# Will this change to a Trainium2 kernel pass its check?

The kernel runs 3 model parts in a row (qformer, siglip, santa) on the 8 cores of one Trainium2 chip. It is written with Tile and Bass and kept as a source tree under src/, which a build step joins into one file. The check builds it, runs it in the instruction-level simulator with the race detector on, and compares the outputs with a reference. The source before the change passes.

## The change

~~~diff
--- a/src/common/matmul.py
+++ b/src/common/matmul.py
@@ -37,6 +37,20 @@
     for _ in range(n):
         ins = kit.pe.matmul(kit.f32(bank), kit.consts.zeros[:, :128], kit.consts.zeros[:, :], start=True, stop=True)
     return s.mark("pe", ins)
+PAUSE = 400
+def pace(s, rounds, bank):
+    kit = s.kit
+    if s.count.get("pe"):
+        s.wait("pe", ("pe", s.count["pe"]))
+    kit.pe.nop(cycle_cnt=1)
+    for k in range(rounds):
+        ins = kit.pe.matmul(kit.f32(bank), kit.consts.zeros[:, :128], kit.consts.zeros[:, :], start=True, stop=True)
+        if k < rounds - 1:
+            kit.pe.nop(cycle_cnt=PAUSE)
+    paced = s.mark("pe", ins)
+    s.banks([paced], bank)
+    s.keep([paced], kit.consts.zeros)
+    return paced
 def affine_col(s, engine, out, in_, gain, bias, after=()):
     if engine == "act":
         return s.op("act", after, s.kit.act.activation, out, in_, ACT.Identity, bias=bias, scale=gain)
--- a/src/qformer/layer.py
+++ b/src/qformer/layer.py
@@ -1,5 +1,5 @@
 from src.common.exchange import gather, scatter
-from src.common.matmul import preload, warm
+from src.common.matmul import pace, preload, warm
 from src.common.order import section
 from src.qformer import close, cross, fold, mlp, scalars, selfattn, source
 from src.siglip import config as after
@@ -14,6 +14,7 @@
             s.wait(engine, biased)
         warm(s, 2, 7)
         turned = selfattn.turn(s, plan)
+        warm(s, 2, 7)
         scores, v_0, v_1 = selfattn.project(s, plan, turned)
         evacs = [source.turn(s, plan, 0, 2, "act")]
         exps, v_1 = selfattn.soften(s, plan, scores, v_1)
@@ -62,6 +63,9 @@
         picked = close.pick(s, plan, plan.all1)
         s.keep(picked, plan.mixT)
         s.rest(plan.all1)
+        s.wait("pe", picked[0])
+        s.banks([warm(s, 3, 5)], 5)
+        s.rest(kit.consts.zeros)
     with section(kit, "first_close") as s:
         paired = source.pair_weights(s, plan)
         projected = close.project(s, plan, FIRST, plan.mixT, plan.w_o)
@@ -82,6 +86,8 @@
         s.banks([normed[2], normed[5]], *FIRST)
         s.rest(plan.mixT, plan.xn, plan.w_o, plan.w_ck, plan.w_cv, plan.w_2, plan.memT, plan.cols_source)
         s.rest(plan.cols_a, *plan.stats.tensors, kit.consts.eye, kit.consts.power, kit.consts.ones)
+        s.banks([warm(s, 2, 5)], 5)
+        s.rest(kit.consts.zeros)
     stream.batch("vec2", gate)
     wires.swap("keys b", source.swap(plan, "keys b"))
 SCORES = (4, 5, 6, 7, 0, 1)
@@ -114,13 +120,16 @@
         gate = s.gate(scored[1])
         exps = [cross.exponentials(s, plan, 1, SCORES, ())]
         first = cross.turn(s, plan, 0, 2, cross.spread(s, plan, 0, ()))
+        warm(s, 3, 4)
         tops = cross.peaks(s, plan, 2, SCORES, scored)
         turned = [first("act")]
         exps.append(cross.exponentials(s, plan, 2, SCORES, [tops]))
         second = cross.turn(s, plan, 1, 3, cross.spread(s, plan, 1, exps[0]))
         turned.append(second("dve"))
+        warm(s, 4, 4)
         marks = [cross.mix(s, plan, CROSS_MIX, h, turned[h]) for h in range(2)]
         third = cross.turn(s, plan, 2, 4, cross.spread(s, plan, 2, exps[1]))
+        warm(s, 1, 7)
         turned.append(third("dve"))
         marks.append(cross.mix(s, plan, CROSS_MIX, 2, turned[2]))
         mixed = selfattn.finish_mix(s, CROSS_MIX, marks, plan.cols_cross[:, 2:4], plan.mix2)
@@ -128,7 +137,7 @@
         s.keep(mixed, plan.mix2)
         s.banks([mixed[0]], 5)
         s.banks([mixed[1]], 6)
-        s.banks([exps[1][1]], 0, 1, 7)
+        s.banks([exps[1][1], marks[2]], 0, 1, 7)
         s.banks([turned[0]], 2)
         s.banks([turned[1]], 3)
         s.banks([turned[2]], 4)
@@ -141,12 +150,17 @@
 def feed_forward(kit, plan, wires, stream, pack):
     consts, rows, sums, banks = kit.consts, (0, 1), (4, 7), (5, 6, 0, 1, 2, 3)
     with section(kit, "second_start") as s:
+        warm(s, 2, 3)
         close.residual_turned(s, rows, plan.b_co, plan.x1T)
+        warm(s, 2, 3)
         pack.turn(s, 2)
         mlp.start(s, plan, sums)
         s.wait("pe", scalars.second_norm(s, plan, 3))
-        warmed = warm(s, 7, 3)
+        warm(s, 2, 3)
+        pace(s, 6, 3)
         picked = close.pick(s, plan, plan.all2)
+        s.wait("pe", picked[0])
+        warmed = warm(s, 3, 3)
         gate = s.gate(picked[0])
         s.keep(picked, plan.mixT, plan.all2)
         s.banks([warmed], *rows, *sums, 3)
@@ -173,6 +187,7 @@
         s.rest(plan.x2T, plan.mixT, plan.xn, plan.w_up, plan.w_down, plan.hid)
         s.rest(pack.cols, plan.cols_c, *plan.stats.tensors, consts.eye, consts.power, consts.eye4, consts.zeros, consts.spill)
         s.banks([hid[5]], 2)
+        pace(s, 7, 5)
     stream.batch("w_o a of siglip", gate)
     wires.post("parts", [scatter(plan.parts[:, :], plan.part[:, :], "R (S r) n -> S (R r) n")])
 def hand_over(kit, plan, wires, stream):
@@ -181,6 +196,7 @@
         summed, rows = fold.rows(s, plan, (5, 6))
         gate = s.gate(summed[0])
         s.keep(summed[1:], plan.parts)
+        pace(s, 13, 1)
         done = fold.hand_over(s, plan, 0, after.EPS, rows)
         s.keep(rows, plan.y0)
         s.keep([done], plan.xn0T)
--- a/src/santa/attention.py
+++ b/src/santa/attention.py
@@ -1,4 +1,4 @@
-from src.common.matmul import chain, copy, flips
+from src.common.matmul import chain, copy, flips, warm
 from src.common.softmax import expo, inverse, peak, share
 from src.santa import config as c
 LAST = slice(0, c.KEYS - 256)
@@ -50,6 +50,7 @@
     turned = kit.bf16(7)[:, : 3 * 192].rearrange("p (j n) -> p j n", j=3)
     parts = ((0, slice(0, 128)), (1, slice(0, 64)))
     at = [kit.f32((5, 6)[n])[rows, : c.KEYS] for n, rows in parts]
+    warm(s, 3, 0)
     tops = [peak(s, soft, slice(n, n + 1), at[n], [scored[n]], rows) for n, rows in parts]
     exps = [expo(s, soft, n, plan.p[rows, n, :], at[n], [tops[n]], rows=rows) for n, rows in parts]
     for n, rows in parts:
@@ -59,6 +60,7 @@
         cols = slice(128 * n, 128 * n + rows.stop)
         moves = [(turned[:, j, cols], p[:, j:256:2]) for j in range(2)]
         flipped = flips(s, [*moves, (turned[LAST, 2, cols], p[:, 256 : c.KEYS])], [shared])
+    warm(s, 2, 0)
     first = copy(s, "dve", plan.pT[:, 0:2, :], turned[:, 0:2, :], [flipped])
     last = copy(s, "act", plan.pT[LAST, 2, :], turned[LAST, 2, :], [flipped, first])
     out = kit.f32(0)[:, : 12 * 16]
--- a/src/santa/layer.py
+++ b/src/santa/layer.py
@@ -1,5 +1,5 @@
 from src.common.exchange import gather, scatter
-from src.common.matmul import warm
+from src.common.matmul import pace, warm
 from src.common.order import section
 from src.santa import attention, close, project
 from src.santa.plan import distances
@@ -12,7 +12,7 @@
         distances(s, plan)
         turned = attention.turn_keys(s, plan, (2, 3, 4, 5), (0, 1, 6, 7))
         keys = attention.keep_keys(s, plan, turned, "act")
-        warm(s, 6, 3)
+        pace(s, 8, 3)
         project.start(s, plan)
         arrived = project.arrive(s, plan, received, columns)
         sent = project.project(s, plan, arrived, joined)
@@ -26,8 +26,9 @@
 def attend(kit, plan, wires):
     with section(kit, "santa_attention") as s:
         attention.start_scores(s, plan)
-        warm(s, 3, 0)
+        pace(s, 5, 0)
         *ready, values = attention.spread(s, plan)
+        warm(s, 2, 0)
         scored = attention.scores(s, plan, ready)
         exps, last, mixed = attention.attend(s, plan, scored, values)
         s.keep([mixed], plan.mix)
@@ -40,7 +41,8 @@
 def finish(kit, plan, wires, x):
     with section(kit, "santa_close") as s:
         close.residual(s, plan, x)
-        warm(s, 6, 2)
+        warm(s, 2, 2)
+        pace(s, 6, 2)
         done = close.project(s, plan)
         s.keep([done], plan.y2)
         s.banks([done], 1, 2)
--- a/src/schedule.py
+++ b/src/schedule.py
@@ -40,6 +40,7 @@
         qformer.cross_start(kit, one, wires)
         qformer.cross_attention(kit, one, wires, stream)
         qformer.feed_forward(kit, one, wires, stream, two.pack)
+        siglip.prepare(kit, two)
         qformer.hand_over(kit, one, wires, stream)
         wires.close()
         wires = Exchange(kit, two.posts(one))
--- a/src/siglip/attention.py
+++ b/src/siglip/attention.py
@@ -1,15 +1,15 @@
-from src.common.matmul import add_col, affine_col, chain, copy, flips
+from src.common.matmul import add_col, affine_col, chain, copy, flips, warm
 from src.common.softmax import expo, inverse, peak, share
 from src.siglip import config as c
 DIMS = slice(0, c.HEAD)
 UNITS = [(h, i) for h in range(c.HEADS) for i in range(2)]
-def arrive(s, plan, received, columns_done):
+def arrive(s, plan, received):
     grouped = received[:, :, :].rearrange("p R (k t r) -> p k t R r", k=c.TILES, t=2)
     marks = []
     for t in range(c.TILES):
         out = plan.hT[:, t, :].rearrange("p (t R r) -> p t R r", t=2, r=16)
         cols = plan.norm_a[:, 0, t : t + 1], plan.norm_a[:, 1, t : t + 1]
-        marks.append(affine_col(s, ("dve", "act")[t % 2], out, grouped[:, t, :, :, :], *cols, [columns_done]))
+        marks.append(affine_col(s, ("dve", "act")[t % 2], out, grouped[:, t, :, :, :], *cols))
     return marks
 def project(s, plan, arrived):
     kit, pack = s.kit, plan.pack
@@ -49,6 +49,8 @@
         done = inverse(s, soft, slice(n, n + 1), [exps[n]])
         shared = share(s, "dve", soft, n, p[:, n, :], [done])
         tiles = kit.bf16((1, 2, 5, 6)[n])[:, 0:256].rearrange("p (k n) -> p k n", k=2)
+        if n != 2:
+            warm(s, 1 if n else 2, (1, 2, 5, 6)[n])
         flipped = flips(s, [(tiles[:, kt, :], p[:, n, kt * 128 : (kt + 1) * 128]) for kt in range(2)], [shared])
         if n == 3:
             s.wait("pe", pad, v_out)
--- a/src/siglip/close.py
+++ b/src/siglip/close.py
@@ -8,8 +8,9 @@
     return copy(s, "dve", plan.x[:, :], all_y0[:, ds(s.kit.half["dve"], 1), :].squeeze(1))
 def first(s, plan, bank):
     return chain(s, s.kit.f32(bank)[:, 0:128], [(s.kit.consts.zeros[:, :128], plan.all_a[:, 7, :])])
-def residual(s, plan, banks, picked):
+def residual(s, plan, banks, picked, fill):
     rows.start(s, banks, s.kit.consts.ones, plan.b_o)
+    fill()
     rows.add(s, banks, s.kit.consts.eye, plan.x, [picked], cols=[CHUNKS[i % 2] for i in range(3)])
 def project(s, plan, banks):
     mix = [plan.all_a[:, r, :] for r in range(8)] + [plan.all_b[:, :]]
--- a/src/siglip/layer.py
+++ b/src/siglip/layer.py
@@ -1,15 +1,18 @@
 from src.common.exchange import gather, scatter
-from src.common.matmul import preload, warm
+from src.common.matmul import pace, preload, warm
 from src.common.order import section
 from src.santa import attention as keys_ahead
 from src.santa import config as after
 from src.siglip import attention, close, fold, mlp
 from src.siglip import config as c
+def prepare(kit, plan):
+    with section(kit, "siglip_scalars") as s:
+        s.op("pool", (), kit.pool.tensor_copy, plan.norm_a[:, :, :], plan.norm_a16[:, :, :])
+        s.rest(plan.norm_a, plan.norm_a16)
 def attend(kit, plan, wires, stream, received):
     with section(kit, "siglip_attention") as s:
-        columns = s.op("pool", (), kit.pool.tensor_copy, plan.norm_a[:, :, :], plan.norm_a16[:, :, :])
-        warm(s, 12, 0)
-        arrived = attention.arrive(s, plan, received, columns)
+        pace(s, 13, 0)
+        arrived = attention.arrive(s, plan, received)
         gate = s.gate(arrived[0])
         q_out, k_out, v_done, scored = attention.project(s, plan, arrived)
         turned, exps, mixed = attention.attend(s, plan, scored, v_done)
@@ -23,7 +26,7 @@
         s.banks([exps[3]], 7, 0)
         s.keep(arrived[-2:], received)
         s.rest(plan.hT, plan.w_q, plan.w_k, plan.w_v, plan.q, plan.k, plan.v, plan.p, plan.pT)
-        s.rest(plan.norm_a, plan.norm_a16, plan.pack.cols, *plan.soft.tensors)
+        s.rest(plan.norm_a, plan.pack.cols, *plan.soft.tensors)
         s.rest(kit.consts.eye, kit.consts.zeros, kit.consts.spill)
     stream.batch("w_up of siglip", gate)
     thin = scatter(plan.all_b[:, :], plan.mix_b[:, :, :], "R i S n -> S (R i) n")
@@ -32,9 +35,11 @@
     rows, sums, banks = (5, 6, 7), (3, 4, 2), (6, 7, 0, 1, 5)
     with section(kit, "siglip_start") as s:
         picked = close.pick(s, plan, all_y0)
-        close.residual(s, plan, rows, picked)
+        warm(s, 2, 0)
+        close.residual(s, plan, rows, picked, lambda: warm(s, 2, 0))
         mlp.start(s, plan, sums)
-        warm(s, 7, 0)
+        warm(s, 2, 0)
+        pace(s, 5, 0)
         arrived = close.first(s, plan, 0)
         gate = s.gate(arrived)
         s.banks([arrived], *rows, *sums, 0)
@@ -64,9 +69,11 @@
 def hand_over(kit, plan, wires, stream, next_plan):
     with section(kit, "siglip_fold") as s:
         turned = keys_ahead.turn_keys(s, next_plan, (0, 1), (6, 7))
+        pace(s, 5, 0)
         summed, rows = fold.rows(s, plan, (3, 4, 2))
         gate = s.gate(summed[0])
         s.keep(summed[2:], plan.parts)
+        pace(s, 11, 1)
         keys = keys_ahead.keep_keys(s, next_plan, turned, "act")
         done = fold.hand_over(s, plan, 5, after.EPS, rows)
         s.keep([done], plan.xn3T)
~~~

## Review

The diff adds pace to src/common/matmul.py and calls s.wait, s.mark, s.banks and s.keep from it, while many warm calls drop their returned mark. From the first hunk: what does warm return, and how do chain and flips take their waits?

~~~text
$ cat -n src/common/matmul.py | sed -n '1,75p'
1	from concourse import mybir
2	ALU = mybir.AluOpType
3	ACT = mybir.ActivationFunctionType
4	def chain(s, out, pairs, after=(), start=True, stop=True, each=None):
5	    s.wait("pe", *after)
6	    last = len(pairs) - 1
7	    for i, (lhs_t, rhs) in enumerate(pairs):
8	        if each:
9	            s.wait("pe", each[i])
10	        ins = s.kit.pe.matmul(out, lhs_t, rhs, start=start and i == 0, stop=stop and i == last)
11	    return s.mark("pe", ins)
12	def flips(s, moves, after=(), base=0):
13	    s.wait("pe", *after)
14	    for out, in_ in moves:
15	        rows = slice(base, base + in_.shape[0])
16	        ins = s.kit.pe.transpose(out, in_, s.kit.consts.eye[rows, rows])
17	    return s.mark("pe", ins)
18	def columns(s, bank, pieces, out):
19	    kit = s.kit
20	    for col, first, row in pieces:
21	        spot = kit.f32(bank)[first : first + row.shape[1], col : col + 1]
22	        ins = kit.pe.matmul(spot, row, kit.consts.ones[:, 0:1], start=True, stop=True)
23	    made = s.mark("pe", ins)
24	    return copy(s, "dve", out[:, :], kit.f32(bank)[:, : out.shape[1]], [made])
25	def add_col(s, engine, out, in_, col, after=(), scale=None):
26	    if engine == "act":
27	        return s.op("act", after, s.kit.act.activation, out, in_, ACT.Identity, bias=col)
28	    call = s.engines[engine].tensor_scalar
29	    if scale is None:
30	        return s.op(engine, after, call, out, in_, col, None, ALU.add)
31	    return s.op(engine, after, call, out, in_, col, scale, ALU.add, ALU.mult)
32	def preload(s, func, after=()):
33	    spill = s.kit.consts.spill[:, :]
34	    return s.op("act", after, s.kit.act.activation, spill, s.kit.consts.zeros[:, 0:1], func)
35	def warm(s, n, bank):
36	    kit = s.kit
37	    for _ in range(n):
38	        ins = kit.pe.matmul(kit.f32(bank), kit.consts.zeros[:, :128], kit.consts.zeros[:, :], start=True, stop=True)
39	    return s.mark("pe", ins)
40	def affine_col(s, engine, out, in_, gain, bias, after=()):
41	    if engine == "act":
42	        return s.op("act", after, s.kit.act.activation, out, in_, ACT.Identity, bias=bias, scale=gain)
43	    return s.op(engine, after, s.engines[engine].tensor_scalar, out, in_, gain, bias, ALU.mult, ALU.add)
44	def copy(s, engine, out, in_, after=(), scale=None):
45	    if scale is not None and engine != "act":
46	        return s.op(engine, after, s.engines[engine].tensor_scalar, out, in_, scale, None, ALU.mult)
47	    if engine == "act":
48	        return s.op("act", after, s.kit.act.activation, out, in_, ACT.Copy, scale=1.0 if scale is None else scale)
49	    return s.op(engine, after, s.engines[engine].tensor_copy, out, in_)
~~~

warm writes a whole f32 bank from consts.zeros and returns a mark on pe; flips waits on pe only for its after marks, chain for its after marks and, where each is given, for each[i] before each matmul. matmul.py shows no definition of section. From the import in the layer.py hunks, src/common/order.py is opened: what do wait, mark, keep, banks, rest and gate record, and what happens on leaving a section?

~~~text
$ cat -n src/common/order.py | sed -n '1,80p'
1	from contextlib import contextmanager
2	ENGINES = ("pe", "act", "dve", "pool")
3	RING = 8
4	VECTORS = 4
5	class Lines:
6	    def __init__(self, tc):
7	        names = [*ENGINES, *(f"load{k}" for k in range(RING)), *(f"vec{k}" for k in range(VECTORS))]
8	        self.semaphores = {name: tc.alloc_semaphore(name) for name in names}
9	        self.gate, self.opened = tc.alloc_semaphore("gate"), 0
10	def whole(tensor):
11	    return tensor[tuple(slice(None) for _ in tensor.shape)]
12	class Section:
13	    def __init__(self, kit, lines, done):
14	        self.kit, self.lines, self.done = kit, lines, done
15	        self.count, self.reached = {}, {}
16	        self.engines = {"pe": kit.pe, "act": kit.act, "dve": kit.dve, "pool": kit.pool, "sp": kit.sp}
17	    def mark(self, line, ins, by=1):
18	        ins.then_inc(self.lines[line], by)
19	        self.count[line] = self.count.get(line, 0) + by
20	        return line, self.count[line]
21	    def wait(self, engine, *marks):
22	        for mark in marks:
23	            line, n = mark
24	            if self.reached.get((engine, line), 0) < n:
25	                self.engines[engine].wait_ge(self.lines[line], n)
26	                self.reached[engine, line] = n
27	    def op(self, engine, after, call, *args, **kwargs):
28	        self.wait(engine, *after)
29	        return self.mark(engine, call(*args, **kwargs))
30	    def gate(self, *marks):
31	        self.wait("pool", *marks)
32	        lines = self.kit.lines
33	        self.kit.pool.nop().then_inc(lines.gate, 1)
34	        lines.opened += 1
35	        return lines.opened
36	    def keep(self, marks, *tensors):
37	        for line, n in marks:
38	            self.done.setdefault((self.lines[line], n), []).extend(whole(t) for t in tensors)
39	    def rest(self, *tensors):
40	        self.keep([*self.count.items()], *tensors)
41	    def banks(self, marks, *numbers):
42	        self.keep(marks, *(self.kit.arena.banks[k] for k in numbers))
43	@contextmanager
44	def section(kit, name):
45	    done = {}
46	    with kit.tc.tile_critical(name=name, done=done):
47	        s = Section(kit, kit.lines.semaphores, done)
48	        yield s
49	        s.rest()
~~~

Leaving a section calls rest with no tensors; done maps a pair of semaphore and count to tensors, and Section.count restarts at zero each time, while the Lines semaphores are shared. Whether a later section waits for the right count is decided by tile_critical. Where does the library define it and handle its done map?

~~~text
$ grep -rnE 'tile_critical|critical_done|\bdone\b' lib/concourse
(library or docs, not printed)
~~~

The grep pointed to lib/concourse/tile_rust.pyi, where line 849 begins tile_critical and line 854 takes done. From that line: what does the definition show of entry waits, release of tensors named in done, tensors not named, and semaphore resets between sections?

~~~text
$ cat -n lib/concourse/tile_rust.pyi | sed -n '849,925p'
(library or docs, not printed)
~~~

The definition there is a bare signature and did not show entry waits, release of named tensors, unnamed tensors or semaphore resets. The words for done= should stand in the documentation. Which lines of docs describe tile_critical and its done marks?

~~~text
$ grep -rnE 'done=|tile_critical.*(wait|semaphore|done|body|order|engine)' docs
(library or docs, not printed)
~~~

The grep pointed to docs/trainium-docs/programming-models/02-tile.md lines 118 to 160: inside a body Tile puts no waits among the instructions, and counts in done run from the section's entry. From that part: how must a body order its own accesses, and what does a mark in done promise?

~~~text
$ cat -n docs/trainium-docs/programming-models/02-tile.md | sed -n '116,172p'
(library or docs, not printed)
~~~

For a section with done=, 02-tile.md said: the kernel orders the instructions of a body against each other, Tile holds a body instruction back until prior work on its operands is over, and listed values must be true. The hazards are banks overwritten by unwaited warm or pace, marks before the last warm, unlisted zeros, and pool blocking in siglip.prepare. From the diff's cross hunk: which marks cover banks 4 and 7 and zeros?

~~~text
$ cat -n src/qformer/layer.py | sed -n '87,166p'
87	SCORES = (4, 5, 6, 7, 0, 1)
88	CROSS_MIX = (5, 6)
89	def cross_start(kit, plan, wires):
90	    with section(kit, "cross_start") as s:
91	        asked = cross.queries(s, plan, 2, ())
92	        third = source.turn_back(s, plan, 3)
93	        scored = cross.scores(s, plan, SCORES, (0, 1), [asked[1]])
94	        evacs = [source.values(s, plan, 0, 0, "act"), source.values(s, plan, 2, 1, "dve")]
95	        tops = [cross.peaks(s, plan, h, SCORES, scored[2 * h : 2 * h + 2]) for h in range(2)]
96	        exps = cross.exponentials(s, plan, 0, SCORES, tops[:1])
97	        out = [evac() for evac in evacs]
98	        s.keep([*out, third], plan.cv)
99	        s.banks(out[:1], 0)
100	        s.banks(out[1:], 1)
101	        s.banks([asked[1]], 2)
102	        s.banks([third], 3)
103	        s.banks(exps[1:], 4, 5)
104	        s.banks(tops[1:], 6, 7)
105	        s.keep([asked[1]], plan.cq_a, plan.cq_b)
106	        s.keep(exps, plan.cp, plan.soft.sm)
107	        s.keep([exps[1], tops[1]], plan.soft.nb)
108	        s.rest(plan.x1T, plan.w_cq, plan.cols_cross, plan.ck_a, plan.v_2, plan.w_cv, plan.memT, kit.consts.eye)
109	    wires.swap("values", source.swap(plan, "values"))
110	    return exps
111	def cross_attention(kit, plan, wires, stream):
112	    with section(kit, "cross_attention") as s:
113	        scored = cross.scores(s, plan, SCORES, (2,), ())
114	        gate = s.gate(scored[1])
115	        exps = [cross.exponentials(s, plan, 1, SCORES, ())]
116	        first = cross.turn(s, plan, 0, 2, cross.spread(s, plan, 0, ()))
117	        tops = cross.peaks(s, plan, 2, SCORES, scored)
118	        turned = [first("act")]
119	        exps.append(cross.exponentials(s, plan, 2, SCORES, [tops]))
120	        second = cross.turn(s, plan, 1, 3, cross.spread(s, plan, 1, exps[0]))
121	        turned.append(second("dve"))
122	        marks = [cross.mix(s, plan, CROSS_MIX, h, turned[h]) for h in range(2)]
123	        third = cross.turn(s, plan, 2, 4, cross.spread(s, plan, 2, exps[1]))
124	        turned.append(third("dve"))
125	        marks.append(cross.mix(s, plan, CROSS_MIX, 2, turned[2]))
126	        mixed = selfattn.finish_mix(s, CROSS_MIX, marks, plan.cols_cross[:, 2:4], plan.mix2)
127	        preload(s, kit.ACT.Gelu_apprx_tanh)
128	        s.keep(mixed, plan.mix2)
129	        s.banks([mixed[0]], 5)
130	        s.banks([mixed[1]], 6)
131	        s.banks([exps[1][1]], 0, 1, 7)
132	        s.banks([turned[0]], 2)
133	        s.banks([turned[1]], 3)
134	        s.banks([turned[2]], 4)
135	        s.keep([scored[1]], plan.cq_b, plan.ck_b)
136	        s.keep([marks[2]], plan.cv, plan.cpT)
137	        s.rest(plan.cp, plan.cols_cross)
138	        s.rest(*plan.soft.tensors, kit.consts.eye, kit.consts.zeros, kit.consts.spill)
139	    stream.batch("w_up", gate)
140	    wires.post("mix2", [gather(plan.all2[:, :, :], plan.mix2[:, :], ROWS)])
141	def feed_forward(kit, plan, wires, stream, pack):
142	    consts, rows, sums, banks = kit.consts, (0, 1), (4, 7), (5, 6, 0, 1, 2, 3)
143	    with section(kit, "second_start") as s:
144	        close.residual_turned(s, rows, plan.b_co, plan.x1T)
145	        pack.turn(s, 2)
146	        mlp.start(s, plan, sums)
147	        s.wait("pe", scalars.second_norm(s, plan, 3))
148	        warmed = warm(s, 7, 3)
149	        picked = close.pick(s, plan, plan.all2)
150	        gate = s.gate(picked[0])
151	        s.keep(picked, plan.mixT, plan.all2)
152	        s.banks([warmed], *rows, *sums, 3)
153	        s.rest(plan.x1T, plan.b_co, plan.b_down, consts.ones, consts.eye, consts.ones4, consts.zeros)
154	    stream.batch("w_v of siglip", gate)
155	    with section(kit, "feed_forward") as s:
156	        projected = close.project(s, plan, rows, plan.mixT, plan.w_co)
157	        gate = s.gate(projected[1])
158	        s.keep(projected, plan.w_co)
159	        normed = close.norm(s, plan, rows, (2, 3), projected, plan.x2T, plan.cols_c, lambda: warm(s, 10, 5))
160	        hid = [mlp.up(s, plan, pack, 0, banks[0], normed), mlp.up(s, plan, pack, 1, banks[1])]
161	        mlp.residual(s, plan, sums)
162	        for m in range(2, 6):
163	            hid.append(mlp.up(s, plan, pack, m, banks[m]))
164	            mlp.down(s, plan, m - 2, sums, hid[m - 2])
165	        mlp.down(s, plan, 4, sums, hid[4])
166	        summed = mlp.down(s, plan, 5, sums, hid[5])
~~~

cross_attention rests zeros and keeps bank 4 under turned[2], after both warm runs there; bank 7 gains marks[2], later on PE than the warm. cross_start keeps banks 4 and 5 under exps[1:]. From the diff's hunk in siglip's attend: which readers use banks 1, 2 and 6, and has PE waited for them before each warm?

~~~text
$ cat -n src/siglip/attention.py | sed -n '5,80p'
5	UNITS = [(h, i) for h in range(c.HEADS) for i in range(2)]
6	def arrive(s, plan, received, columns_done):
7	    grouped = received[:, :, :].rearrange("p R (k t r) -> p k t R r", k=c.TILES, t=2)
8	    marks = []
9	    for t in range(c.TILES):
10	        out = plan.hT[:, t, :].rearrange("p (t R r) -> p t R r", t=2, r=16)
11	        cols = plan.norm_a[:, 0, t : t + 1], plan.norm_a[:, 1, t : t + 1]
12	        marks.append(affine_col(s, ("dve", "act")[t % 2], out, grouped[:, t, :, :, :], *cols, [columns_done]))
13	    return marks
14	def project(s, plan, arrived):
15	    kit, pack = s.kit, plan.pack
16	    head = lambda h: slice(h * c.HEAD, (h + 1) * c.HEAD)
17	    pairs = lambda w, h: [(w[:, t, head(h)], plan.hT[:, t, :]) for t in range(c.TILES)]
18	    q, k, v = kit.f32(1)[DIMS, :], [kit.f32(b)[DIMS, 0:256] for b in (2, 4)], kit.f32(3)
19	    for h in range(c.HEADS):
20	        q_done = chain(s, q[:, h * 256 : (h + 1) * 256], pairs(plan.w_q, h), each=None if h else arrived)
21	    for h in range(c.HEADS):
22	        at = q[:, h * 256 : (h + 1) * 256]
23	        q_out = add_col(s, "dve", plan.q[:, h, :], at, pack.col("b_q", h, DIMS), [q_done], c.SCALE)
24	    k_out = []
25	    for h, engine in enumerate(("act", "dve")):
26	        done = chain(s, k[h], pairs(plan.w_k, h))
27	        k_out.append(add_col(s, engine, plan.k[:, h, :], k[h], pack.col("b_k", h, DIMS), [done]))
28	    rows = lambda i: [(plan.hT[:, t, i * 128 : (i + 1) * 128], plan.w_v[:, t, :]) for t in range(c.TILES)]
29	    chain(s, v[:, 0 : c.COLS], rows(0))
30	    scored = score(s, plan, q_out, k_out)
31	    v_done = chain(s, v[:, c.COLS : 2 * c.COLS], rows(1))
32	    return q_out, k_out, v_done, scored
33	def score(s, plan, q_out, k_out):
34	    units = []
35	    for (h, i), bank in zip(UNITS, (5, 6, 7, 0)):
36	        out, q = s.kit.f32(bank)[:, 0:256], plan.q[:, h, i * 128 : (i + 1) * 128]
37	        units.append((out, chain(s, out, [(q, plan.k[:, h, :])], [q_out, k_out[h]])))
38	    return units
39	def attend(s, plan, scored, v_done):
40	    kit, soft, p = s.kit, plan.soft, plan.p
41	    pad = s.op("pool", (), kit.pool.memset, plan.v[:, :, c.HEAD : 2 * c.HEAD], 0.0)
42	    tops = [peak(s, soft, slice(n, n + 1), out, [mark]) for n, (out, mark) in enumerate(scored)]
43	    exps = [expo(s, soft, n, p[:, n, :], out, [tops[n]]) for n, (out, _) in enumerate(scored)]
44	    heads = plan.v[:, :, :].rearrange("p i (g d) -> p i g d", g=3)[:, :, 0::2, :]
45	    v_out = copy(s, "act", heads, kit.f32(3)[:, : 2 * c.COLS].rearrange("p (i h d) -> p i h d", i=2, h=2), [v_done])
46	    turned, wide, thin = [], kit.f32(4)[:, 0:256], kit.f32(3)[: c.THIN, 0:256]
47	    pairs = lambda h, cols: [(plan.v[:, kt, cols], plan.pT[:, h, kt, :]) for kt in range(2)]
48	    for n, (h, i) in enumerate(UNITS):
49	        done = inverse(s, soft, slice(n, n + 1), [exps[n]])
50	        shared = share(s, "dve", soft, n, p[:, n, :], [done])
51	        tiles = kit.bf16((1, 2, 5, 6)[n])[:, 0:256].rearrange("p (k n) -> p k n", k=2)
52	        flipped = flips(s, [(tiles[:, kt, :], p[:, n, kt * 128 : (kt + 1) * 128]) for kt in range(2)], [shared])
53	        if n == 3:
54	            s.wait("pe", pad, v_out)
55	            chain(s, wide, pairs(0, slice(0, 128)), turned[0:2], stop=False)
56	        turned.append(copy(s, "act" if n % 2 else "dve", plan.pT[:, h, :, i * 128 : (i + 1) * 128], tiles, [flipped]))
57	    chain(s, wide, pairs(1, slice(c.HEAD, c.HEAD + 128)), turned[2:4], start=False)
58	    mixed = chain(s, thin, pairs(1, slice(c.HEAD + 128, 3 * c.HEAD)))
59	    return turned, exps, mixed
60	def send_copies(s, plan, mixed):
61	    kit, pack, rows = s.kit, plan.pack, slice(0, c.THIN)
62	    pair = lambda t, n: t[:n, 0:2, :].rearrange("p i n -> p (i n)")
63	    a = add_col(s, "dve", pair(plan.mix_a, 128), kit.f32(4)[:, 0:256], pack.col("b_v", 0), [mixed])
64	    b = add_col(s, "act", pair(plan.mix_b, c.THIN), kit.f32(3)[rows, 0:256], pack.col("b_v", 1, rows), [mixed])
65	    marks = []
66	    for tensor, first, n in ((plan.mix_a, a, 128), (plan.mix_b, b, c.THIN)):
67	        rest = tensor[:, 2:8, :].rearrange("p (c i) n -> p c (i n)", i=2)
68	        marks.append(copy(s, "dve", rest, pair(tensor, n).unsqueeze(1).to_broadcast([n, 3, 256]), [first]))
69	    return (a, b), marks
~~~

In siglip's attend the warm banks 1 and 2 were read by q_out and k_out, which score waits for on PE; bank 6 was read by exps[1], ahead of the flips at n of 1. That closes banks 1, 2 and 6. From the diff's schedule.py hunk: what stands before and after siglip.prepare, and where are the vectors loaded?

~~~text
$ cat -n src/schedule.py | sed -n '1,75p'
1	from concourse import mybir
2	from concourse.bass import ds
3	from src.common.arena import Arena
4	from src.common.consts import Consts
5	from src.common.exchange import Exchange
6	from src.common.kit import Kit
7	from src.common.matmul import preload
8	from src.common.order import section
9	from src.common.stream import Stream, small
10	from src.qformer import layer as qformer
11	from src.qformer.loads import early_vectors
12	from src.qformer.loads import late_vectors as qformer_vectors
13	from src.qformer.loads import source as qformer_source
14	from src.qformer.plan import Plan as QformerPlan
15	from src.santa import layer as santa
16	from src.santa.loads import late_vectors as santa_vectors
17	from src.santa.loads import source as santa_source
18	from src.santa.plan import Plan as SantaPlan
19	from src.santa.plan import constants as santa_constants
20	from src.siglip import layer as siglip
21	from src.siglip.loads import late_vectors as siglip_vectors
22	from src.siglip.loads import source as siglip_source
23	from src.siglip.plan import Plan as SiglipPlan
24	def run(tc, ins, outs):
25	    with tc.nc.sbuf_tensor("slab", [128, Arena.total()], mybir.dt.uint8):
26	        kit = Kit(tc, ins, outs, tc.nc.sbuf_base - Arena.total())
27	        kit.consts = Consts(kit)
28	        one = QformerPlan(kit)
29	        two = SiglipPlan(kit, one.end)
30	        three = SantaPlan(kit, two.end)
31	        loads = [*qformer_source(kit, one), *siglip_source(kit, two), *santa_source(kit, three)]
32	        vectors = [*qformer_vectors(kit, one, two.pack), *siglip_vectors(kit, two), *santa_vectors(kit, three)]
33	        stream = Stream(kit, between(loads, vectors, "w_co"))
34	        wires = Exchange(kit, one.posts())
35	        start(kit, one, two, three)
36	        stream.batch("w_o", flight=4)
37	        qformer.self_attention(kit, one, wires)
38	        qformer.source_keys(kit, one, wires, stream)
39	        qformer.first_close(kit, one, wires, stream)
40	        qformer.cross_start(kit, one, wires)
41	        qformer.cross_attention(kit, one, wires, stream)
42	        qformer.feed_forward(kit, one, wires, stream, two.pack)
43	        qformer.hand_over(kit, one, wires, stream)
44	        wires.close()
45	        wires = Exchange(kit, two.posts(one))
46	        qformer.rows_out(kit, one, wires)
47	        siglip.attend(kit, two, wires, stream, one.all_xn0T)
48	        siglip.feed_forward(kit, two, wires, stream, one.all_y0)
49	        qformer.output(kit, one)
50	        siglip.hand_over(kit, two, wires, stream, three)
51	        wires.close()
52	        wires = Exchange(kit, three.posts(two))
53	        siglip.rows_out(kit, two, wires)
54	        santa.columns(kit, three, wires, two.all_xn3T)
55	        santa.attend(kit, three, wires)
56	        siglip.output(kit, two)
57	        santa.finish(kit, three, wires, two.x2_cols)
58	        wires.close()
59	        santa.output(kit, three)
60	def between(loads, vectors, name):
61	    at = [load[0] for load in loads].index(name) + 1
62	    return [*loads[:at], ("vec2", None, vectors), *loads[at:]]
63	def start(kit, one, two, three):
64	    with section(kit, "start") as s:
65	        zeros = kit.consts.fill(s)
66	        kit.read_half("dve")
67	        read = s.op("dve", (), kit.dve.memset, three.own32[:, ds(kit.half["dve"], 1)], 0.0)
68	        for line, loads in zip(("vec0", "vec3"), early_vectors(kit, one)):
69	            small(s, line, "act", loads)
70	        built = kit.consts.build(s)
71	        s.keep([preload(s, kit.ACT.Exp, [zeros])], kit.consts.spill)
72	        two.pack.clear(s)
73	        blank = s.op("pool", [built], kit.pool.memset, three.all_y2[:, :, :], 0.0)
74	        s.keep([blank], three.all_y2)
75	        s.wait("pool", read)
~~~

The diff puts siglip.prepare between feed_forward and hand_over, lines 42 and 43 of schedule.py before the change; line 62 puts the vectors under vec2, which the first_close hunk shows batched, though whether norm_a16 belongs there is open. From the diff's siglip.prepare hunk: where are norm_a and norm_a16 placed, loaded and used?

~~~text
$ grep -rnE 'norm_a\b|norm_a16|two\.end|one\.end|self\.end|def (place|at|tensor|total|free|reuse|over)\b|alloc_sbuf_tensor_at|def batch|late_vectors\(|xn0T *=|all_y0 *=|self\.parts? *=|y0 *=' src
src/schedule.py:29:        two = SiglipPlan(kit, one.end)
src/schedule.py:30:        three = SantaPlan(kit, two.end)
src/common/arena.py:27:    def total():
src/common/arena.py:29:    def place(self, name, zone, at, shape, dtype=BF16):
src/common/arena.py:35:        return self.nc.alloc_sbuf_tensor_at(name, list(shape), dtype, offset=self.base + start + at)
src/common/stream.py:5:    def batch(self, until, gate=None, flight=RING):
src/qformer/plan.py:104:        self.end = at + Soft.size(12) + Stats.size(3)
src/qformer/loads.py:21:def late_vectors(kit, plan, pack):
src/santa/loads.py:13:def late_vectors(kit, plan):
src/build.py:181:    def place(name):
src/siglip/layer.py:10:        columns = s.op("pool", (), kit.pool.tensor_copy, plan.norm_a[:, :, :], plan.norm_a16[:, :, :])
src/siglip/layer.py:26:        s.rest(plan.norm_a, plan.norm_a16, plan.pack.cols, *plan.soft.tensors)
src/siglip/plan.py:38:        vectors |= {"s_norm_a16": bf(128, 2, c.TILES), "s_norm_a": ([128, 2, c.TILES], F32)}
src/siglip/plan.py:39:        self.b_o, self.b_down, self.norm_a16, self.norm_a = lay("vec", vectors, at).values()
src/siglip/plan.py:43:        self.end = at + Soft.size(4) + Stats.size(6)
src/siglip/attention.py:11:        cols = plan.norm_a[:, 0, t : t + 1], plan.norm_a[:, 1, t : t + 1]
src/siglip/loads.py:19:def late_vectors(kit, plan):
src/siglip/loads.py:24:        yield column(plan.norm_a16, plan.norm_a16[:, i, :], ins["siglip_" + name])
~~~

norm_a and norm_a16 are laid in zone vec from an offset, at, whose value the grep does not show (siglip/plan.py 38, 39), norm_a16 loaded by late_vectors (loads.py 24); norm_a's users stand in siglip. The lay routine stays unread. Still open, among others: bank 0 in santa, bank 7 in self-attention, bank 5 in first_close and feed_forward. From the santa hunks: what do spread and attend put in bank 0, and who reads it?

~~~text
$ cat -n src/santa/attention.py | sed -n '5,72p'
5	NEW = slice(64, 64 + c.BLOCK)
6	def turn_keys(s, plan, pairs, banks):
7	    turned = []
8	    for m, number in zip(pairs, banks):
9	        bank = s.kit.bf16(number)[:, : 5 * 128]
10	        done = flips(s, [(bank[:, j * 128 : (j + 1) * 128], plan.k[:, m, j, :]) for j in range(5)])
11	        turned.append((m, bank.rearrange("p (j i n) -> p i n j", j=5, i=2), done))
12	    return turned
13	def keep_keys(s, plan, turned, engine):
14	    marks = []
15	    for m, bank, done in turned:
16	        for i in range(2):
17	            out = plan.kT[:, 2 * m + i, : c.PAST].rearrange("p (n j) -> p n j", j=5)
18	            mark = copy(s, engine, out, bank[:, i, :, :], [done])
19	        marks.append(mark)
20	    return marks
21	def spread(s, plan):
22	    kit, thin = s.kit, c.THIN
23	    part = lambda at: plan.received[:, :, c.COLS + at : c.COLS + at + thin]
24	    row = copy(s, "act", plan.k_row[:, :].rearrange("p (R n) -> p R n", R=8), part(0))
25	    values = part(thin).unsqueeze(1).to_broadcast([c.BLOCK, c.BLOCK, 8, thin])
26	    v_out = copy(s, "pool", plan.v[NEW, :, 2, :].rearrange("p b (R n) -> p b R n", R=8), values)
27	    heads = kit.bf16(3)[:, : c.HEADS * c.BLOCK]
28	    own = [plan.received[:, g // 2, g % 2 * 128 : g % 2 * 128 + 128] for g in range(c.HEADS)]
29	    flipped = flips(s, [(heads[:, g * c.BLOCK : (g + 1) * c.BLOCK], query) for g, query in enumerate(own)])
30	    turned = kit.bf16(4)[:, : c.BLOCK]
31	    key = flips(s, [(turned, plan.k_row[:, :])], [row])
32	    by_pair = heads.rearrange("p (g m i) -> p i m g", g=c.HEADS, i=2)
33	    for i in range(2):
34	        q_out = copy(s, "dve", plan.q[:, i::2, 16 * i : 16 * i + 16], by_pair[:, i, :, :], [flipped], scale=c.SCALE)
35	    k_out = copy(s, "dve", plan.kT[:, :, c.PAST :], turned.unsqueeze(1).to_broadcast([128, c.BLOCK, c.BLOCK]), [key])
36	    return q_out, k_out, v_out
37	def regions(kit):
38	    return [kit.f32((5, 6)[m // 4])[m % 4 * 32 : m % 4 * 32 + 32, : c.KEYS] for m in range(6)]
39	def start_scores(s, plan):
40	    for m, out in enumerate(regions(s.kit)):
41	        chain(s, out, [(plan.own[:, :], plan.far[:, m, :])], stop=False)
42	def scores(s, plan, spread_marks):
43	    kit, marks = s.kit, []
44	    s.wait("pe", *spread_marks)
45	    for m, out in enumerate(regions(kit)):
46	        marks.append(chain(s, out, [(plan.q[:, b, :], plan.kT[:, b, :]) for b in (2 * m, 2 * m + 1)], start=False))
47	    return marks[3], marks[5]
48	def attend(s, plan, scored, values):
49	    kit, soft = s.kit, plan.soft
50	    turned = kit.bf16(7)[:, : 3 * 192].rearrange("p (j n) -> p j n", j=3)
51	    parts = ((0, slice(0, 128)), (1, slice(0, 64)))
52	    at = [kit.f32((5, 6)[n])[rows, : c.KEYS] for n, rows in parts]
53	    tops = [peak(s, soft, slice(n, n + 1), at[n], [scored[n]], rows) for n, rows in parts]
54	    exps = [expo(s, soft, n, plan.p[rows, n, :], at[n], [tops[n]], rows=rows) for n, rows in parts]
55	    for n, rows in parts:
56	        p = plan.p[rows, n, :]
57	        done = inverse(s, soft, slice(n, n + 1), [exps[n]], rows)
58	        shared = share(s, "dve", soft, n, p, [done], rows)
59	        cols = slice(128 * n, 128 * n + rows.stop)
60	        moves = [(turned[:, j, cols], p[:, j:256:2]) for j in range(2)]
61	        flipped = flips(s, [*moves, (turned[LAST, 2, cols], p[:, 256 : c.KEYS])], [shared])
62	    first = copy(s, "dve", plan.pT[:, 0:2, :], turned[:, 0:2, :], [flipped])
63	    last = copy(s, "act", plan.pT[LAST, 2, :], turned[LAST, 2, :], [flipped, first])
64	    out = kit.f32(0)[:, : 12 * 16]
65	    s.wait("pe", last, values)
66	    for b in range(c.BLOCK):
67	        cols = slice(16 * b, 16 * b + 16)
68	        for j, rows in ((0, slice(0, 128)), (1, slice(0, 128)), (2, LAST)):
69	            ins = kit.pe.matmul(out[:, cols], plan.v[rows, b, j, :], plan.pT[rows, j, cols], start=j == 0, stop=j == 2)
70	    mixed = s.mark("pe", ins)
71	    return exps, last, copy(s, "dve", plan.mix[:, :], out, [mixed])
~~~

santa's spread uses banks 3 and 4, scores 5 and 6, turned 7; bank 0 is written at lines 64 to 69, its reader follows at 71, after the warms. That closes bank 0 there. From the diff's first qformer/layer.py hunks: what marks hold bank 5 in self_attention and first_close, and what used banks 5 and 7 before the new warms?

~~~text
$ cat -n src/qformer/layer.py | sed -n '7,86p'
7	FIRST = (6, 1)
8	def self_attention(kit, plan, wires):
9	    consts = kit.consts
10	    with section(kit, "self_attention") as s:
11	        warm(s, 7, 7)
12	        biased = scalars.self_attention(s, plan, 6)
13	        for engine in ("act", "dve"):
14	            s.wait(engine, biased)
15	        warm(s, 2, 7)
16	        turned = selfattn.turn(s, plan)
17	        scores, v_0, v_1 = selfattn.project(s, plan, turned)
18	        evacs = [source.turn(s, plan, 0, 2, "act")]
19	        exps, v_1 = selfattn.soften(s, plan, scores, v_1)
20	        def fill(h):
21	            if h == 0:
22	                evacs.append(source.turn_rest(s, plan, 0, 3, "dve"))
23	            if h == 2:
24	                evacs.append(source.turn(s, plan, 1, 7, "dve"))
25	        marks, _, mixed = selfattn.mix(s, plan, exps, (v_0, v_1), fill)
26	        out = [evac() for evac in evacs]
27	        later = [
28	            source.turn(s, plan, 2, 4, "act"),
29	            source.turn(s, plan, 3, 0, "dve"),
30	            source.turn_rest(s, plan, 2, 5, "act"),
31	        ]
32	        out += [evac() for evac in later]
33	        for mark, bank in zip(out, (2, 3, 7, 4, 0, 5)):
34	            s.banks([mark], bank)
35	        s.keep(mixed, plan.mix1)
36	        s.banks([mixed[0]], 6)
37	        s.banks([mixed[1]], 1)
38	        s.keep([marks[2]], plan.xs, plan.x, plan.xqT, plan.xsT, plan.w_q, plan.w_k, plan.w_v)
39	        s.keep([marks[2]], plan.q_a, plan.q_b, plan.k_a, plan.k_b)
40	        s.keep([marks[2]], plan.v, plan.p, plan.pT)
41	        s.rest(plan.mem, plan.memT, plan.cols_self, *plan.soft.tensors, consts.eye, consts.zeros, consts.ones)
42	    wires.post("mix1", [gather(plan.all1[:, :, :], plan.mix1[:, :], ROWS)])
43	def source_keys(kit, plan, wires, stream):
44	    with section(kit, "source_keys") as s:
45	        started = close.residual(s, FIRST, plan.b_o, plan.x)
46	        biased = scalars.source(s, plan, 3)
47	        a = source.keys(s, plan, 2, [biased])
48	        gate = s.gate(a)
49	        normed = scalars.first_norm(s, plan, 7)
50	        s.keep([a], plan.ck_a)
51	        s.banks([a], 2)
52	        s.banks([biased], 3)
53	        s.banks([normed], 7)
54	        s.keep([started], plan.x, plan.b_o, kit.consts.eye)
55	        s.keep([normed], kit.consts.ones)
56	        s.banks([started], *FIRST)
57	        s.rest(plan.memT, plan.w_ck, plan.cols_source)
58	    stream.batch("vec1", gate)
59	    wires.swap("keys a", source.swap(plan, "keys a"))
60	def first_close(kit, plan, wires, stream):
61	    with section(kit, "first_pick") as s:
62	        picked = close.pick(s, plan, plan.all1)
63	        s.keep(picked, plan.mixT)
64	        s.rest(plan.all1)
65	    with section(kit, "first_close") as s:
66	        paired = source.pair_weights(s, plan)
67	        projected = close.project(s, plan, FIRST, plan.mixT, plan.w_o)
68	        gate = s.gate(projected[1])
69	        evac = []
70	        def fill():
71	            evac.append(source.third_head(s, plan, 4, paired))
72	            evac.append(scalars.cross(s, plan, 7))
73	        normed = close.norm(s, plan, FIRST, (0, 3), projected, plan.x1T, plan.cols_a, fill)
74	        s.banks(evac[1:], 7)
75	        out = evac[0]()
76	        s.keep(out[:1], plan.ck_b)
77	        s.keep(out[1:], plan.v_2)
78	        s.banks(out, 4)
79	        s.keep([normed[2], normed[5]], plan.x1T)
80	        s.banks([normed[2]], 0)
81	        s.banks([normed[5]], 3)
82	        s.banks([normed[2], normed[5]], *FIRST)
83	        s.rest(plan.mixT, plan.xn, plan.w_o, plan.w_ck, plan.w_cv, plan.w_2, plan.memT, plan.cols_source)
84	        s.rest(plan.cols_a, *plan.stats.tensors, kit.consts.eye, kit.consts.power, kit.consts.ones)
85	    stream.batch("vec2", gate)
86	    wires.swap("keys b", source.swap(plan, "keys b"))
~~~

self_attention keeps bank 5 under the sixth entry of out; first_pick and first_close give it a mark from the new warm, and in self_attention line 30 passes bank 5 to source.turn_rest. The lines did not show which banks selfattn.turn uses, so bank 7 before the new warm stays open, as does the lay routine behind norm_a. Does the changed kernel pass?

## Verdict

1. The change adds dummy matmuls on PE (warm, pace) and moves the norm_a copy into siglip.prepare, before hand_over.
2. Between engines, order inside a body comes from the kernel's own waits; with done=, Tile holds a body instruction back until prior work on its operands is over (02-tile.md), and keep, rest and banks fill the done map (order.py 36-42).
3. cross_attention: cross_start keeps bank 4 under exps[1:] (103), and turned[2] follows both warms there. Bank 7 was read by exponentials 1; the second turn takes exps[0] through spread, whose body was not read. marks[2] now covers the warm. zeros is rested (138).
4. siglip attend: score waits for q_out and k_out (37), freeing banks 1 and 2; the flips at n of 1 follow exps[1], freeing bank 6. pace on bank 0 precedes score's matmul there.
5. santa: bank 0 gets its result at 64-69, after the warms.
6. first_pick and first_close mark bank 5 from the new warm. In feed_forward mlp.down takes hid[0] (164), likely freeing bank 5 before pace.
7. norm_a: prepare rests both tensors, so Tile likely orders arrive's reads without columns_done. The load is likely in vec2, after first_close's gate, so pool should not block.
8. Among the open points: selfattn.turn's banks against the new warm on bank 7, lay's bytes, hand_over's bank 1, and the end of feed_forward. The weightiest is bank 7; a warm on it already stood just before turn, which closes nothing, but an overlap seems unlikely. The kernel likely passes.

Forecast: passes.

## The check

~~~text
tile_stack_qformer_siglip_santa.py: 40 modules, 1865 lines
Relative error of output 0 in the simulator: 4.841e-03
Relative error of output 1 in the simulator: 5.892e-03
Relative error of output 2 in the simulator: 6.663e-03
1 passed
~~~

## What the pass rests on

The check passed, so the open points on bank 7, bank 1 and norm_a did not fire. The warm in siglip's attend shares its bank with the tile that flips fills next, and nothing but PE order keeps the zeros below the transposes. From the f32 and bf16 names there: are both views of the same bank tensor, and how are those banks allocated?

~~~text
$ grep -rnE 'def f32|def bf16|banks|psum|view|bitcast' src/common
src/common/norm.py:14:    def view(self, chunks, rows):
src/common/arena.py:25:        self.banks = [nc.alloc_psum_tensor(f"bank{i}", [128, 512], F32) for i in range(8)]
src/common/arena.py:45:    def f32(self, bank):
src/common/arena.py:46:        return self.banks[bank][:, :]
src/common/arena.py:47:    def bf16(self, bank):
src/common/arena.py:48:        return self.banks[bank][:, :].bitcast(BF16)
src/common/order.py:41:    def banks(self, marks, *numbers):
src/common/order.py:42:        self.keep(marks, *(self.kit.arena.banks[k] for k in numbers))
src/common/rows.py:7:def start(s, banks, ones, bias):
src/common/rows.py:8:    for bank, at in zip(banks, cuts(len(banks))):
src/common/rows.py:11:def add(s, banks, eye, x, after=(), cols=None):
src/common/rows.py:12:    for bank, at in zip(banks, cols or cuts(len(banks))):
src/common/rows.py:15:def fold(s, banks, parts):
src/common/rows.py:16:    kit, chunks = s.kit, cuts(len(banks))
src/common/rows.py:17:    return [chain(s, region(kit, bank, 32), [(kit.consts.fold[:, :], parts[:, at])]) for bank, at in zip(banks, chunks)]
src/common/rows.py:18:def evacuate(s, engines, banks, out, after, rows=128):
src/common/rows.py:19:    chunks = zip(engines, banks, cuts(len(banks)), after)
src/common/vectors.py:32:        s.banks([done], bank)
src/common/matmul.py:51:    s.banks([paced], bank)
~~~

arena.py lines 45 to 48 show f32 and bf16 as views of one bank tensor from line 25, so a warm after the flips would overwrite the transposed tile itself. From the diff's hunk in siglip's attend: in which order do the warm and the flips stand, and does the copy wait on anything but the mark of the flips?

~~~text
$ cat -n src/siglip/attention.py | sed -n '46,62p'
46	    turned, wide, thin = [], kit.f32(4)[:, 0:256], kit.f32(3)[: c.THIN, 0:256]
47	    pairs = lambda h, cols: [(plan.v[:, kt, cols], plan.pT[:, h, kt, :]) for kt in range(2)]
48	    for n, (h, i) in enumerate(UNITS):
49	        done = inverse(s, soft, slice(n, n + 1), [exps[n]])
50	        shared = share(s, "dve", soft, n, p[:, n, :], [done])
51	        tiles = kit.bf16((1, 2, 5, 6)[n])[:, 0:256].rearrange("p (k n) -> p k n", k=2)
52	        if n != 2:
53	            warm(s, 1 if n else 2, (1, 2, 5, 6)[n])
54	        flipped = flips(s, [(tiles[:, kt, :], p[:, n, kt * 128 : (kt + 1) * 128]) for kt in range(2)], [shared])
55	        if n == 3:
56	            s.wait("pe", pad, v_out)
57	            chain(s, wide, pairs(0, slice(0, 128)), turned[0:2], stop=False)
58	        turned.append(copy(s, "act" if n % 2 else "dve", plan.pT[:, h, :, i * 128 : (i + 1) * 128], tiles, [flipped]))
59	    chain(s, wide, pairs(1, slice(c.HEAD, c.HEAD + 128)), turned[2:4], start=False)
60	    mixed = chain(s, thin, pairs(1, slice(c.HEAD + 128, 3 * c.HEAD)))
61	    return turned, exps, mixed
62	def send_copies(s, plan, mixed):
~~~

Line 58 shows that the copy into plan.pT waits for the mark flipped only, and lines 52 to 54 put the warm ahead of the flips on PE, in the same bank. With the two statements exchanged, does the race detector name the bank between the warm's write and the copy's read, or does another message come first?

In siglip's attend the added warm writes zeros over the same PSUM bank that flips then fills with the transposed softmax rows, and the copy into plan.pT waits only for the mark of flips. PE order, warm before flips, is the guard: the flips mark then also covers the warm. With warm issued after flips, no wait orders its write against the copy's read on DVE or Activation, so the race detector should report a data race on the bank.

~~~diff
--- a/src/siglip/attention.py
+++ b/src/siglip/attention.py
@@ -49,9 +49,9 @@
         done = inverse(s, soft, slice(n, n + 1), [exps[n]])
         shared = share(s, "dve", soft, n, p[:, n, :], [done])
         tiles = kit.bf16((1, 2, 5, 6)[n])[:, 0:256].rearrange("p (k n) -> p k n", k=2)
+        flipped = flips(s, [(tiles[:, kt, :], p[:, n, kt * 128 : (kt + 1) * 128]) for kt in range(2)], [shared])
         if n != 2:
             warm(s, 1 if n else 2, (1, 2, 5, 6)[n])
-        flipped = flips(s, [(tiles[:, kt, :], p[:, n, kt * 128 : (kt + 1) * 128]) for kt in range(2)], [shared])
         if n == 3:
             s.wait("pe", pad, v_out)
             chain(s, wide, pairs(0, slice(0, 128)), turned[0:2], stop=False)
~~~

Data race: the race detector should report a RaceCondition on bank1, between the warm's matmul on PE and the copy of the transposed tile into plan.pT on DVE, in section siglip_attention.

~~~text
tile_stack_qformer_siglip_santa.py: 40 modules, 1865 lines
E   concourse.bass_interp.WorkerRaceCondition: Worker process crashed during simulation: 1 (exit code 1), 2 (exit code 1), 3 (exit code 1), 4 (exit code 1), 5 (exit code 1), 6 (exit code 1), 7 (exit code 1), 8 (exit code 1)
E   Worker 1 raised bass_rust.PsumBankConflict: PSUM bank conflict (core 0): DVE READ(bank1) and the earlier PE WRITE(bank1) both use PSUM bank 1, partitions 0-31, and nothing orders them: the earlier instruction is PE instruction #566 and engine DVE is only synchronized with PE instructions through #565. Two engines may not access one 2048-byte PSUM bank within the same 32-partition quadrant at the same time, reads included and whether or not their bytes overlap (here partitions 0-127 on PE and 0-127 on DVE): the bank is one single-ported RAM per partition and the hardware does not arbitrate. On trn2 the NEFF runs to completion and NRT reports TRAINIUM_NC_ERROR_TYPE_PSUM_COLLISION (NRT_EXEC_COMPLETED_WITH_ERR, code 1004), a colliding read can return corrupted data and a colliding Activation or DVE write is mostly dropped; measured for every pairing of a PE write, an Activation read or write and a DVE read or write in one block, clean across quadrants and across banks. Order the two with a semaphore wait, or put them on different banks. (neuron-cc's scheduler fences such pairs, in a 
E   Prior Instruction I-1885 :  PE Matmult out=[dt.float32@bank1_set:[[512, 128], [1, 512]]] in=[dt.bfloat16@timed_kernel/zeros_102_set:[[512, 128], [1, 512]], dt.bfloat16@timed_kernel/zeros_102_set:[[512, 128], [1, 128]]] start_tensor_calc=True stop_tensor_calc=True tile_size=(128, 128) tile_position=(0, 0)  layer=timed_kernel
E   Current Instruction I-1888 : DVE TensorCopy wait:S[pe]>=145 out=[dt.bfloat16@timed_kernel/s_pT_192_set:[[1024, 128], [256, 2], [1, 128]]] in=[dt.bfloat16@bank1_set:[[1024, 128], [1, 256]]]  update:S[dve]++1 layer=timed_kernel
E   Prior WRITE AP: PhysicalAccessPattern(ap=[[512, 128], [1, 512]], offset=0, dtype=dt.float32, dynamic_ap_info=None, memref='bank1', memsetref='bank1_set', shape_register=None, bass_ap=None)
E   Current READ AP: PhysicalAccessPattern(ap=[[1024, 128], [1, 256]], offset=0, dtype=dt.bfloat16, dynamic_ap_info=None, memref='bank1', memsetref='bank1_set', shape_register=None, bass_ap=None)
E   Prior Instruction Traceback:
E     File "test_sim_stack_qformer_siglip_santa.py", line 1161, in test_tile_stack_qformer_siglip_santa
E       _rtest()
E     File "test_sim_stack_qformer_siglip_santa.py", line 867, in test_tile_stack_qformer_siglip_santa
E       _ret = tile_stack_qformer_siglip_santa_kernel(tc, ins, outs)
E     File "src/main.py:6, in tile_stack_qformer_siglip_santa_kernel
E       schedule__run(tc, ins, outs)
E     File "src/schedule.py:48, in schedule__run
E       siglip_layer__attend(kit, two, wires, stream, one.all_xn0T)
E     File "src/siglip/layer.py:18, in siglip_layer__attend
E       turned, exps, mixed = siglip_attention__attend(s, plan, scored, v_done)
E     File "src/siglip/attention.py:54, in siglip_attention__attend
E       common_matmul__warm(s, 1 if n else 2, (1, 2, 5, 6)[n])
E     File "src/common/matmul.py:38, in common_matmul__warm
E       ins = kit.pe.matmul(kit.f32(bank), kit.consts.zeros[:, :128], kit.consts.zeros[:, :], start=True, stop=True)
E   Current Instruction Traceback:
E     File "test_sim_stack_qformer_siglip_santa.py", line 1161, in test_tile_stack_qformer_siglip_santa
E       _rtest()
E     File "test_sim_stack_qformer_siglip_santa.py", line 867, in test_tile_stack_qformer_siglip_santa
E       _ret = tile_stack_qformer_siglip_santa_kernel(tc, ins, outs)
E     File "src/main.py:6, in tile_stack_qformer_siglip_santa_kernel
E       schedule__run(tc, ins, outs)
E     File "src/schedule.py:48, in schedule__run
E       siglip_layer__attend(kit, two, wires, stream, one.all_xn0T)
E     File "src/siglip/layer.py:18, in siglip_layer__attend
E       turned, exps, mixed = siglip_attention__attend(s, plan, scored, v_done)
E     File "src/siglip/attention.py:58, in siglip_attention__attend
E       turned.append(common_matmul__copy(s, "act" if n % 2 else "dve", plan.pT[:, h, :, i * 128 : (i + 1) * 128], tiles, [flipped]))
E     File "src/common/matmul.py:63, in common_matmul__copy
E       return s.op(engine, after, s.engines[engine].tensor_copy, out, in_)
E     File "src/common/order.py:29, in op
E       return self.mark(engine, call(*args, **kwargs))
E   (The other workers' errors are in this exception's `raised`, and on stderr.)
1 failed
~~~

## Why

In src/siglip/attention.py, attend issues each added warm on PE before the flips that fill the same PSUM bank, and the copy into plan.pT waits for the flips' mark on semaphore pe, so that wait covers the warm too. With the two statements exchanged the run failed: worker 1 raised PsumBankConflict, since DVE's read of bank1 was synchronized with PE only through #565 and the warm's write was #566. This bears out the order at bank 1; the runs do not isolate the other warm and pace sites or the norm_a move. The try had forecast RaceCondition; the raised name was PsumBankConflict. In these runs the copy from bank 1 into plan.pT held where its awaited mark followed the PE writes issued to that bank before the copy, and failed where one of them came after the mark.

Read before the verdict: src/common/matmul.py:1-75, src/common/order.py:1-80, lib/concourse/tile_rust.pyi:849-925, docs/trainium-docs/programming-models/02-tile.md:116-172, src/qformer/layer.py:87-166, src/siglip/attention.py:5-80, src/schedule.py:1-75, src/santa/attention.py:5-72, src/qformer/layer.py:7-86.
